# Will this change to a Trainium2 kernel pass its check?

The kernel runs 3 model parts in a row (dino, conformer, roberta) on the 8 cores of one Trainium2 chip. It is written with Tile and Bass and kept as a source tree under src/, which a build step joins into one file. The check builds it, runs it in the instruction-level simulator with the race detector on, and compares the outputs with a reference. The source before the change passes.

## The change

~~~diff
--- a/src/dino/ln1.py
+++ b/src/dino/ln1.py
@@ -4,6 +4,7 @@
 from src.dino.config import CHUNKS, D, EPS, KT
 from src.dino.traffic import to_pair
 HALF = KT // 2
+THIRD = D // 3
 class Chunk:
     def __init__(self, k, c, lease, banks):
         self.k, self.c, self.n = k, c, CHUNKS[c][1]
@@ -11,16 +12,23 @@
         rows = lease.tile([P, D], BF16, "rows", bufs=2)
         bank_of = lambda n: banks.tile([P, 8 * P], BF16, f"turned{len(self.banks)}")
         self.turns = Turn(k.prog, rows, self.norm, bank_of, features=lambda j: slice(j, D, KT))
+    def x(self, i):
+        if self.c == 0:
+            return self.k.xt0[i][:]
+        return self.k.xt[self.c - 1][0 : self.n, i * THIRD : (i + 1) * THIRD]
     def count(self, pieces=range(3)):
-        x = self.k.xt[self.c]
         for i in pieces:
-            self.norm.count(x[0 : self.n, i * 512 : (i + 1) * 512])
+            self.norm.count(self.x(i))
         if 2 in pieces:
             self.norm.aggregate()
     def scale(self):
         self.norm.invert(EXP)
     def normalize(self):
-        return self.turns.normalize(slice(0, D), self.k.xt[self.c][0 : self.n])
+        if self.c:
+            return self.turns.normalize(slice(0, D), self.k.xt[self.c - 1][0 : self.n])
+        for i in range(3):
+            last = self.turns.normalize(slice(i * THIRD, (i + 1) * THIRD), self.x(i))
+        return last
     def turn(self):
         self.banks = []
         for half in range(2):
--- a/src/dino/plan.py
+++ b/src/dino/plan.py
@@ -38,11 +38,12 @@
         x_in, ins, keep = self.areas["x_in"], self.ins, self.areas["keep"]
         packed = lambda name: weight(f"dino_{name}", ins[name], KT, packed=True)
         self.raw_q, self.raw_k, self.raw_v = packed("w_q"), packed("w_k"), packed("w_v")
-        self.xt = [x_in.tile([P, D], BF16, f"xt{c}") for c in range(NC)]
-        chunk = lambda c, i, n: fill(f"dino_x{c}", self.xt[c], (self.xt[c][0:n], ins["x"][i : i + n, :]))
-        cols = [slice(i * D // 3, (i + 1) * D // 3) for i in range(3)]
-        self.x0_loads = [fill(f"dino_x0_{i}", self.xt[0], (self.xt[0][:, c], ins["x"][0:P, c])) for i, c in enumerate(cols)]
-        x = self.x_loads = [None, *(chunk(c, *CHUNKS[c]) for c in range(1, NC))]
+        self.xt0 = [x_in.tile([P, D // 3], BF16, f"xt0_{i}") for i in range(3)]
+        self.xt = [x_in.tile([P, D], BF16, f"xt{c}") for c in range(1, NC)]
+        third = lambda i, t: fill(f"dino_x0_{i}", t, (t[:], ins["x"][0:P, i * D // 3 : (i + 1) * D // 3]))
+        chunk = lambda c, i, n, t: fill(f"dino_x{c}", t, (t[0:n], ins["x"][i : i + n, :]))
+        self.x0_loads = [third(i, t) for i, t in enumerate(self.xt0)]
+        x = self.x_loads = [None, *(chunk(c, *CHUNKS[c], t) for c, t in enumerate(self.xt, 1))]
         row = lambda name: ins[name][:]
         self.ln1_row = x_in.tile([2, D], BF16, "ln1_row")
         gain_bias = ((self.ln1_row[i : i + 1, :], row(n).unsqueeze(0)) for i, n in enumerate(("g_a", "b_a")))
--- a/src/dino/start.py
+++ b/src/dino/start.py
@@ -124,7 +124,7 @@
             chunks[c + 1].count(range(1, 3))
     def prefetch(self):
         k = self.k
-        k.areas["x_in"].end(*(f"xt{c}" for c in range(NC)), "ln1_row")
+        k.areas["x_in"].end(*(f"xt0_{i}" for i in range(3)), *(f"xt{c}" for c in range(1, NC)), "ln1_row")
         k.raw_q.end()
         k.raw_k.end()
         k.plan_late_loads()
~~~

## Review

The diff splits chunk 0's tile xt[0] into three tiles xt0_i and shifts the index of xt by one. Which lines in src/ still read xt, x0_loads, x_loads, or the area x_in, and do any still use the old indices?

~~~text
$ grep -rnE '\bxt\b|xt0|x0_loads|x_loads|x_in\b|"xt|dino_x' src
src/dino/start.py:23:    k.areas["x_in"].end()
src/dino/start.py:38:        k.stream.upto(k.x0_loads[-1])
src/dino/start.py:39:        k.stream.upto(k.x_loads[-1], behind=k.stream.sections[0])
src/dino/start.py:127:        k.areas["x_in"].end(*(f"xt{c}" for c in range(NC)), "ln1_row")
src/dino/plan.py:10:    Area("x_in", 23),
src/dino/plan.py:38:        x_in, ins, keep = self.areas["x_in"], self.ins, self.areas["keep"]
src/dino/plan.py:41:        self.xt = [x_in.tile([P, D], BF16, f"xt{c}") for c in range(NC)]
src/dino/plan.py:42:        chunk = lambda c, i, n: fill(f"dino_x{c}", self.xt[c], (self.xt[c][0:n], ins["x"][i : i + n, :]))
src/dino/plan.py:44:        self.x0_loads = [fill(f"dino_x0_{i}", self.xt[0], (self.xt[0][:, c], ins["x"][0:P, c])) for i, c in enumerate(cols)]
src/dino/plan.py:45:        x = self.x_loads = [None, *(chunk(c, *CHUNKS[c]) for c in range(1, NC))]
src/dino/plan.py:47:        self.ln1_row = x_in.tile([2, D], BF16, "ln1_row")
src/dino/plan.py:50:        self.bias_row, bias_row = lone_row("bias_row", x_in, [row("b_q"), row("b_k"), row("b_v")], HD)
src/dino/plan.py:54:        self.stream.plan(*self.x0_loads, ln1_row, x[1], self.raw_q, bias_row, self.raw_k, *x[2:], self.raw_v, self.vec_load)
src/dino/ln1.py:15:        x = self.k.xt[self.c]
src/dino/ln1.py:23:        return self.turns.normalize(slice(0, D), self.k.xt[self.c][0 : self.n])
src/schedule.py:56:        open_late(c, self.roberta.x_in)
src/schedule.py:58:        mlp_2(c, self.roberta.x_in, self.beside_mlp_2)
src/roberta/start.py:18:        k.transpose(ps[:, j, :], k.x_in[:, X, feat(1, 4 * g + j)])
src/roberta/start.py:29:    k.nc.vector.tensor_tensor(out=res[:], in0=k.x_in[:, X, :], in1=k.bo_row[:], op=ALU.add)
src/roberta/plan.py:8:    Area("x_in", 4),
src/roberta/plan.py:27:        self.x_in = self.areas["x_in"].tile([P, 2, D], BF16, "x_in")
src/conformer/mlp_1.py:74:    c.areas["x_in"].end()
src/conformer/plan.py:12:    Area("x_in", 8),
src/conformer/plan.py:54:        keep, x_in = self.areas["keep"], self.areas["x_in"]
src/conformer/plan.py:55:        self.xs = [x_in.tile([P, D], BF16, f"x_{j}") for j in range(SLOTS)]
~~~

The grep shows readers of self.k.xt in src/dino/ln1.py alone, both rewritten by the diff, and the area x_in of size 23 at src/dino/plan.py:10. What are the area sizes, NC's source, the fill calls, and the stream order in src/dino/plan.py?

~~~text
$ cat -n src/dino/plan.py | sed -n '1,75p'
1	import concourse.bass as bass
2	from src.common.arena import Area
3	from src.common.names import BF16, CORES, F32, P
4	from src.common.program import Layer
5	from src.common.stream import Load, Weight, fill, weight
6	from src.common.vectors import ColumnVectors, lone_row, rows_of
7	from src.dino.config import CHUNKS, COL_V, D, E, FH, FT, G, H, HD, KH, KN, KT, NC, NT, T, TG, TL
8	AREAS = (
9	    Area("keep", 13, whole=True),
10	    Area("x_in", 23),
11	    Area("ln1", 14),
12	    Area("attention", 74),
13	    Area("exps", 12),
14	    Area("exact", 22),
15	    Area("mlp", 48),
16	    Area("ln2", 6),
17	    Area("gates", 4, bufs=3),
18	    Area("down", 1, bufs=3),
19	    Area("turned_ps", banks=2),
20	    Area("qk_ps", banks=6, bufs=2),
21	    Area("attention_ps", banks=8),
22	    Area("mlp_ps", banks=8),
23	    Area("down_ps", banks=5, bufs=5),
24	    Area("rows_ps", banks=2, bufs=2),
25	)
26	FC = 512
27	NFC = FH // FC
28	FPC = FC // P
29	DR = 4
30	VW = E + 2
31	OUT_CHUNKS = ((0, 2, 0), (0, 2, 1), (2, 2, 0), (2, 2, 1), (4, 2, 0), (4, 2, 1))
32	WIDE = ("b_o", "ls_a", "g_m", "b_m", "b_down", "ls_m", "b_gate", "b_up")
33	class Dino(Layer):
34	    def __init__(self, prog, ins, out):
35	        super().__init__(prog, "dino", AREAS, ins, out)
36	        self.plan_loads()
37	    def plan_loads(self):
38	        x_in, ins, keep = self.areas["x_in"], self.ins, self.areas["keep"]
39	        packed = lambda name: weight(f"dino_{name}", ins[name], KT, packed=True)
40	        self.raw_q, self.raw_k, self.raw_v = packed("w_q"), packed("w_k"), packed("w_v")
41	        self.xt = [x_in.tile([P, D], BF16, f"xt{c}") for c in range(NC)]
42	        chunk = lambda c, i, n: fill(f"dino_x{c}", self.xt[c], (self.xt[c][0:n], ins["x"][i : i + n, :]))
43	        cols = [slice(i * D // 3, (i + 1) * D // 3) for i in range(3)]
44	        self.x0_loads = [fill(f"dino_x0_{i}", self.xt[0], (self.xt[0][:, c], ins["x"][0:P, c])) for i, c in enumerate(cols)]
45	        x = self.x_loads = [None, *(chunk(c, *CHUNKS[c]) for c in range(1, NC))]
46	        row = lambda name: ins[name][:]
47	        self.ln1_row = x_in.tile([2, D], BF16, "ln1_row")
48	        gain_bias = ((self.ln1_row[i : i + 1, :], row(n).unsqueeze(0)) for i, n in enumerate(("g_a", "b_a")))
49	        ln1_row = fill("ln1_row", self.ln1_row, *gain_bias).on(self.nc.scalar)
50	        self.bias_row, bias_row = lone_row("bias_row", x_in, [row("b_q"), row("b_k"), row("b_v")], HD)
51	        bias_row.on(self.nc.scalar)
52	        self.vec = ColumnVectors(self.nc, "dino", {name: rows_of(ins[name]) for name in WIDE})
53	        self.vec_load = self.vec.load(keep)
54	        self.stream.plan(*self.x0_loads, ln1_row, x[1], self.raw_q, bias_row, self.raw_k, *x[2:], self.raw_v, self.vec_load)
55	    def plan_late_loads(self):
56	        rank = self.prog.rank
57	        self.w_o = self._w_o()
58	        self.w_down = self._w_down(self.nc.sync.snap(rank % 2))
59	        self.gate, self.up = ([self._gate_up(name, c) for c in range(NFC)] for name in ("w_gate", "w_up"))
60	        rows = self.ins["x"][bass.ds(rank // 2 * TL, TL), :].rearrange("(g p) d -> p g d", g=G)
61	        own_x = fill("own_x", self.own_x, (self.own_x[:], rows))
62	        scale = fill("ls_row", self.ls_row, (self.ls_row[:], self.ins["ls_a"][:].partition_broadcast(P)))
63	        pairs = [w for pair in zip(self.gate, self.up) for w in pair]
64	        self.stream.plan(own_x, scale, *self.w_o, *pairs, self.w_down)
65	    def _gate_up(self, name, c):
66	        return weight(f"dino_{name}{c}", self.ins[name][:, c * FC : (c + 1) * FC], 3)
67	    def _w_o(self):
68	        w = self.ins["w_o"]
69	        third = w[:, :].rearrange("(m two s) n -> two s m n", s=HD, two=2)[:, P:HD]
70	        def thirds(m):
71	            return lambda t: [(t[i * E : (i + 1) * E], third[i, :, m : m + 2, :]) for i in range(2)]
72	        both = lambda r: lambda t: [(t[:, 0], w[r * HD : r * HD + P, :])]
73	        slots = [Load(f"w_oA{r}", [P, 1, D], both(r)) for r in range(CORES)]
74	        pairs = [Load(f"w_oB{m}", [P, 2, D], thirds(m)) for m in (0, 2)]
75	        return [*slots, *pairs]
~~~

The grep shows x0_loads and x_loads used at src/dino/start.py:38-39 and the area ended at lines 23 and 127. In what order do the counts, normalize calls and stream waits run, and when is x_in ended?

~~~text
$ cat -n src/dino/start.py | sed -n '1,70p'
1	from src.common.names import ALU, BF16, F32, P, spread_inner
2	from src.common.order import follow
3	from src.common.stream import BRISK, EASY, STEADY
4	from src.dino.config import (
5	    BIAS_K01, BIAS_Q01, BIAS_QK2, BIAS_V01, BIAS_V2, COL_K01, COL_Q01, COL_QK2, COL_V, E, EPS, HD, KT, NC, T,
6	)
7	from src.dino.guard import Judge, make_guard_constants, squares
8	from src.dino.ln1 import Chunk, store_params, turn_params
9	from src.dino.projections import EarlyV, Projection, finish_bias, project, project_bias, raw, scale_weights, swap_head2
10	V_FIRST = 3
11	def ln1_and_qk(k):
12	    k.nc.scalar.preload_act_table_set("natural_log_exp_and_others")
13	    with (
14	        k.areas["ln1"] as lease,
15	        k.areas["turned_ps"] as turn_ps,
16	        k.areas["qk_ps"] as qk_ps,
17	    ):
18	        sq = {n: lease.tile([P, T], BF16, f"sq_{n}") for n in ("q01", "k01", "qk2")}
19	        stage = Start(k, lease, turn_ps, qk_ps, sq)
20	        stage.begin()
21	        stage.chunks_and_projections()
22	        stage.judge()
23	    k.areas["x_in"].end()
24	class Start:
25	    def __init__(self, k, lease, turn_ps, qk_ps, sq):
26	        self.k, self.lease, self.turn_ps, self.qk_ps, self.sq = k, lease, turn_ps, qk_ps, sq
27	    def acc(self, name):
28	        return self.qk_ps.tile([P, 512], F32, name)
29	    def project(self, c, peer, *what):
30	        project(self.k, self.qk_ps, c, peer, *what)
31	    def warm(self, n, behind=None):
32	        first = self.k.prog.warm(1, self.spare)
33	        if behind is not None:
34	            follow(self.k.tc, first, behind, "spread over PE's wait")
35	        self.k.prog.warm(n - 1, self.spare)
36	    def begin(self):
37	        k = self.k
38	        k.stream.upto(k.x0_loads[-1])
39	        k.stream.upto(k.x_loads[-1], behind=k.stream.sections[0])
40	        k.prog.read_rank()
41	        k.consts.first()
42	        k.consts.epsilon(EPS)
43	        make_guard_constants(k)
44	        k.prog.warm(9, self.acc("q01")[:])
45	        params, self.spare = self.acc("k01"), self.acc("k01")[:]
46	        turn_params(k, params, k.ln1_row)
47	        self.chunks = [Chunk(k, c, self.lease, self.turn_ps) for c in range(NC)]
48	        first = self.chunks[0]
49	        self.warm(3)
50	        first.count()
51	        self.warm(2, first.norm.last)
52	        first.scale()
53	        self.warm(2, store_params(k, params))
54	        first.normalize()
55	        first.turn()
56	        first.store(0, on_act=True)
57	        first.store(1, on_act=True)
58	        first.send()
59	    def chunks_and_projections(self):
60	        k, nc, chunks = self.k, self.k.nc, self.chunks
61	        raw_q, raw_k = raw(k.raw_q), raw(k.raw_k)
62	        own_bias = lambda i, a, b: k.bias_row[:, i, a:b]
63	        k.bias_ps = self.acc("qk2")
64	        self.warm(3)
65	        chunks[1].count()
66	        self.warm(2, chunks[1].norm.last)
67	        project_bias(k, BIAS_Q01, 0, raw_q[:, :, 0:P], own_bias(0, 0, P))
68	        chunks[1].scale()
69	        scale_weights(k, COL_Q01, raw_q, HD, range(0, 3), nc.vector)
70	        chunks[1].normalize()
~~~

The plan lines show three equal thirds with the same total bytes, imports Area from src.common.arena, and start.py:54 calls first.normalize() before first.turn(). How does src/common/arena.py place a tile and end one by name, and does the name scheme matter?

~~~text
$ cat -n src/common/arena.py | sed -n '30,109p'
30	        self.tags = 0
31	    def grains(self, n):
32	        return -(-n // self.grain) * self.grain
33	    def take(self, n, who, high=False):
34	        n = self.grains(n)
35	        at = self.space.take(n, high)
36	        if at is None:
37	            raise MemoryError(f"{who} wants {n} bytes; free: {self.space.free}; taken:\n{self.map()}")
38	        self.taken[at] = n, who
39	        return at
40	    def give(self, at):
41	        n, _ = self.taken.pop(at)
42	        self.space.give(at, n)
43	    def map(self):
44	        return "\n".join(f"  {at:6d} {n:6d} {who}" for at, (n, who) in sorted(self.taken.items()))
45	    def place(self, at, shape, dtype, name, bufs=1, tag=None):
46	        self.tags += 1
47	        return self.pool.tile(shape, dtype, name=name, tag=tag or f"{name}.{self.tags}", bufs=bufs, offset=at)
48	class Arena:
49	    def __init__(self, tc, stack):
50	        size = free_sbuf_bytes_per_partition(tc) // GRAIN * GRAIN
51	        self.sbuf = Memory(stack.enter_context(tc.sbuf_pool(name="sbuf", bufs=1)), size, GRAIN)
52	        self.psum = Memory(stack.enter_context(tc.psum_pool(name="psum", bufs=1)), BANK * BANKS, BANK)
53	    def areas(self, layer, *areas):
54	        return {a.name: Lease(self.psum if a.banks else self.sbuf, layer, a) for a in areas}
55	class Area:
56	    def __init__(self, name, kib=0, banks=0, whole=False, bufs=1):
57	        self.name, self.banks, self.whole, self.bufs = name, banks, whole, bufs
58	        self.size = BANK * banks or 1024 * kib
59	class Ring:
60	    def __init__(self, at, size, bufs, tag):
61	        self.at, self.size, self.bufs, self.tag = at, size, bufs, tag
62	class Lease:
63	    def __init__(self, memory, layer, area):
64	        self.memory, self.area, self.name = memory, area, f"{layer} {area.name}"
65	        self.rings, self.used, self.at = {}, 0, None
66	    def tile(self, shape, dtype, name, tag=None, bufs=None):
67	        tag, bufs = tag or name, bufs or self.area.bufs
68	        if tag not in self.rings:
69	            size = self.memory.grains(bytes_of(shape, dtype))
70	            self.memory.tags += 1
71	            self.rings[tag] = Ring(self._take(size * bufs, tag), size, bufs, f"{self.name}.{tag}.{self.memory.tags}")
72	        ring = self.rings[tag]
73	        assert bytes_of(shape, dtype) <= ring.size, f"{name}: larger than the first tile of {ring.tag}"
74	        return self.memory.place(ring.at, shape, dtype, name, ring.bufs, ring.tag)
75	    def _take(self, n, tag):
76	        self.used += n
77	        if self.used > self.area.size:
78	            raise MemoryError(f"{self.name}: {self.used} bytes with {tag}, its plan says {self.area.size}")
79	        if not self.area.whole:
80	            return self.memory.take(n, f"{self.name}.{tag}")
81	        if self.at is None:
82	            self.at = self.memory.take(self.area.size, self.name)
83	        return self.at + self.used - n
84	    def end(self, *tags):
85	        if self.area.whole:
86	            assert not tags, "it ends as a whole"
87	            self.memory.give(self.at)
88	            self.rings, self.used, self.at = {}, 0, None
89	            return
90	        for tag in tags or list(self.rings):
91	            ring = self.rings.pop(tag)
92	            self.used -= ring.size * ring.bufs
93	            self.memory.give(ring.at)
94	    def __enter__(self):
95	        return self
96	    def __exit__(self, kind, *_):
97	        if kind is None:
98	            self.end()
99	class BankQueue:
100	    def __init__(self, psum):
101	        self.psum, self.at = psum, psum.take(BANK * BANKS, "banks")
102	        self.free = list(range(BANKS))
103	        self.held = {}
104	    def bank(self, shape, dtype=F32, n=1):
105	        free = self.free
106	        starts = [b for b in free if n == 1 or (b % 2 == 0 and b + 1 in free)]
107	        first = min(starts, key=lambda b: max(free.index(b + i) for i in range(n)))
108	        for i in range(n):
109	            free.remove(first + i)
~~~

The plan lines show fill imported from src.common.stream and self.stream.plan called at line 54, and start.py:38-39 calls upto with stream.sections[0]. How are fills issued, and on which queue?

~~~text
$ cat -n src/common/stream.py | sed -n '1,80p'
1	from src.common.names import BF16, P, bytes_of
2	from src.common.order import follow
3	RING = 8
4	EASY, STEADY, BRISK = 2, 3, 5
5	class Load:
6	    def __init__(self, name, shape, copies, tile=None):
7	        self.name, self.shape, self.copies, self.tile = name, list(shape), copies, tile
8	        self.kib = shape[0] * bytes_of(shape, BF16) // 1024
9	        self.at, self.loads, self.queue = None, [self], None
10	    def on(self, engine):
11	        self.queue = engine
12	        return self
13	    def place(self, sbuf):
14	        if self.tile is None:
15	            self.sbuf, self.at = sbuf, sbuf.take(bytes_of(self.shape, BF16), self.name, high=True)
16	            self.tile = sbuf.place(self.at, self.shape, BF16, self.name)
17	        return self.copies(self.tile)
18	    def end(self):
19	        self.sbuf.give(self.at)
20	        self.at = None
21	def fill(name, tile, *copies):
22	    return Load(name, tile.shape, lambda t: copies, tile)
23	class Weight:
24	    def __init__(self, name, loads, per, reads=0):
25	        self.name, self.loads, self.per = name, loads, per
26	        self.reads = [reads] * len(loads)
27	    def __call__(self, k, lo=0, n=None):
28	        i, j = divmod(k, self.per)
29	        load = self.loads[i]
30	        if load.at is None:
31	            raise ValueError(f"{load.name} is used before its load or after its end")
32	        part = load.tile[:, j, lo : lo + n if n else load.shape[2]]
33	        if self.reads[i]:
34	            self.reads[i] -= 1
35	            if self.reads[i] == 0:
36	                load.end()
37	        return part
38	    def tiles(self):
39	        return [load.tile for load in self.loads]
40	    def end(self):
41	        for load in self.loads:
42	            load.end()
43	def weight(name, src, per, packed=False, reads=0):
44	    rows, cols = src.shape
45	    order = "(p k) n -> p k n" if packed else "(k p) n -> p k n"
46	    loads = []
47	    for i in range(rows // (per * P)):
48	        part = src[i * per * P : (i + 1) * per * P, :].rearrange(order, p=P)
49	        loads.append(Load(f"{name}_{i}", [P, per, cols], lambda t, part=part: [(t[:], part)]))
50	    return Weight(name, loads, per, reads)
51	class Stream:
52	    def __init__(self, tc, sbuf):
53	        self.tc, self.nc, self.sbuf = tc, tc.nc, sbuf
54	        self.sems = [tc.alloc_semaphore(f"stream{i}") for i in range(RING)]
55	        self.todo, self.sections, self.issued = [], [], 0
56	        self.held = None
57	    def plan(self, *weights):
58	        for w in weights:
59	            self.todo += w.loads
60	    def hold(self, inst):
61	        self.held = inst
62	    def upto(self, weight, behind=None, depth=RING):
63	        self._run(self.todo.index(weight.loads[-1]) + 1, behind, depth)
64	    def run_kib(self, kib, behind=None, depth=RING):
65	        n = 0
66	        while kib > 0:
67	            kib -= self.todo[n].kib
68	            n += 1
69	        self._run(n, behind, depth)
70	    def _run(self, n, behind, depth):
71	        for _ in range(n):
72	            self._issue(self.todo.pop(0), self.held if behind is None else behind, depth)
73	            behind = self.held = None
74	    def _issue(self, load, behind, depth):
75	        sem = self.sems[self.issued % RING]
76	        self.issued += 1
77	        copies = load.place(self.sbuf)
78	        with self.tc.tile_critical(name=load.name, done={(sem, 16 * len(copies)): [load.tile]}) as section:
79	            for dst, src in copies:
80	                (load.queue or self.nc.sync).dma_start(out=dst, in_=src).then_inc(sem, 16)
~~~

The ln1.py hunk builds Turn(k.prog, rows, ...) and now calls turns.normalize three times for chunk 0, where one call stood before. Where are Turn and its normalize, and who else calls them or the norm's last instruction?

~~~text
$ grep -rnE 'class Turn|class .*Norm|def normalize|\.normalize\(|Turn\(|norm\.last|def count|def aggregate|def invert|KT =|^NC|^CHUNKS|^D\b|^D,' src
src/dino/config.py:4:D = 1536
src/dino/config.py:5:KT = D // P
src/dino/config.py:18:CHUNKS = ((0, P), (P, P), (2 * P, P), (3 * P, P), (4 * P, E))
src/dino/config.py:19:NC = len(CHUNKS)
src/dino/start.py:51:        self.warm(2, first.norm.last)
src/dino/start.py:54:        first.normalize()
src/dino/start.py:66:        self.warm(2, chunks[1].norm.last)
src/dino/start.py:70:        chunks[1].normalize()
src/dino/start.py:113:        chunks[c].normalize()
src/dino/attention.py:37:    def normalize(self, safe, groups, read_all_first):
src/dino/attention.py:101:                pair_normal = sec.normalize(k.safe[:, 3:4], pair_groups(k), True)
src/dino/attention.py:115:        for _ in sec.normalize(k.safe[:, 2:3], head2_groups(k), False):
src/dino/ln1.py:13:        self.turns = Turn(k.prog, rows, self.norm, bank_of, features=lambda j: slice(j, D, KT))
src/dino/ln1.py:14:    def count(self, pieces=range(3)):
src/dino/ln1.py:22:    def normalize(self):
src/dino/ln1.py:23:        return self.turns.normalize(slice(0, D), self.k.xt[self.c][0 : self.n])
src/common/norm.py:14:    def count(self, *chunks):
src/common/norm.py:19:    def aggregate(self):
src/common/norm.py:23:    def invert(self, how):
src/common/norm.py:33:    def invert_root(self):
src/common/norm.py:59:    def normalize(self, out, x):
src/common/order.py:20:    def count(self, name):
src/common/vectors.py:30:    def count(self, vector):
src/common/turns.py:7:class Turn:
src/common/turns.py:16:    def normalize(self, cols, x):
src/common/turns.py:17:        return self.moments.normalize(self.rows[0 : self.n, cols], x)
src/common/turns.py:38:        self.normalize(run_of(*spans[1]), x_of(*spans[1]))
src/common/turns.py:45:                    self.normalize(run_of(*spans[i + 2]), x_of(*spans[i + 2]))
src/common/turns.py:60:                self.normalize(run_of(at, n), x_of(at, n))
src/common/turns.py:67:        self.normalize(run_of(*span), x_of(*span))
src/common/softmax.py:24:    def invert(self):
src/roberta/norm.py:6:class Norm:
src/roberta/norm.py:19:    def normalize(self, ch):
src/roberta/norm.py:24:            self.turn = Turn(
src/roberta/norm.py:28:        return self.turn.normalize(col(ch), self.z[:, col(ch)])
src/roberta/norm.py:47:        m.normalize(out[:, b], z[:, b])
src/roberta/config.py:6:D = 1024
src/roberta/steps.py:80:            "n": lambda: norm.normalize(n),
src/conformer/norm.py:8:def counted(c, x):
src/conformer/norm.py:16:    return Turn(c.prog, rows, m, lambda n: c.acc(f"turned_{name}", BF16), dst_of, affine, func=func)
(44 lines in all)
~~~

Arena takes space per tag; with D = 1536 (config.py:4), three thirds sum to one old tile. Stream._issue (stream.py:78) passes done with load.tile, so each x0 fill now names its own tile. What do the following lines do with sem, depth and behind?

~~~text
$ cat -n src/common/stream.py | sed -n '74,100p'
74	    def _issue(self, load, behind, depth):
75	        sem = self.sems[self.issued % RING]
76	        self.issued += 1
77	        copies = load.place(self.sbuf)
78	        with self.tc.tile_critical(name=load.name, done={(sem, 16 * len(copies)): [load.tile]}) as section:
79	            for dst, src in copies:
80	                (load.queue or self.nc.sync).dma_start(out=dst, in_=src).then_inc(sem, 16)
81	        if behind is not None:
82	            follow(self.tc, section, behind, "the stream moves on behind this")
83	        if load.queue:
84	            return
85	        if depth < RING and len(self.sections) >= depth:
86	            follow(self.tc, section, self.sections[-depth], "leave room for instructions and exchanges")
87	        self.sections.append(section)
~~~

The grep placed Turn at src/common/turns.py:7 and its normalize at lines 16-17, writing rows[0:n, cols]. How does rows get its bytes, and what does turn read?

~~~text
$ cat -n src/common/turns.py | sed -n '1,70p'
1	from src.common.matmul import copy, scale_and_shift, turn_tiles
2	from src.common.names import ACTF, P
3	def plain(k):
4	    return slice(k * P, (k + 1) * P)
5	def run_of(k, n):
6	    return slice(k * P, (k + n) * P)
7	class Turn:
8	    def __init__(
9	        self, prog, rows, moments, bank_of, dst_of=None, affine=None, features=plain, done_with=None, func=ACTF.Identity
10	    ):
11	        self.nc, self.n = prog.nc, moments.n
12	        self.ident = prog.consts.ident[0 : self.n, 0 : self.n]
13	        self.rows, self.moments, self.bank_of, self.dst_of = rows, moments, bank_of, dst_of
14	        self.affine, self.features, self.done_with, self.func = affine, features, done_with, func
15	        self.turned, self.last_in_bank = {}, {}
16	    def normalize(self, cols, x):
17	        return self.moments.normalize(self.rows[0 : self.n, cols], x)
18	    def turn(self, ks):
19	        bank = self.bank_of(len(ks))
20	        for i, k in enumerate(ks):
21	            self.turned[k] = bank[:, i * P : i * P + self.n]
22	            self.last_in_bank[k] = bank if k == ks[-1] else None
23	        src = lambda k: self.rows[0 : self.n, self.features(k)]
24	        turn_tiles(self.nc, self.turned.get, src, self.ident, ks)
25	        return bank
26	    def read(self, k, on_act):
27	        gain, shift = self.affine(k)
28	        on_act = on_act or self.func != ACTF.Identity
29	        scale_and_shift(self.nc, self.dst_of(k), self.turned[k], gain, shift, on_act, self.func)
30	        if self.done_with and self.last_in_bank[k] is not None:
31	            self.done_with(self.last_in_bank[k])
32	    def read_bank(self, bank, dst, on_act):
33	        tiles = bank.rearrange("p (i t) -> p i t", t=P)[:, 0 : dst.shape[1], 0 : self.n]
34	        return copy(self.nc, dst, tiles, on_act)
35	    def in_step(self, x_of, blocks, use=None):
36	        spans = block_spans(blocks)
37	        self._block(spans[0], x_of)
38	        self.normalize(run_of(*spans[1]), x_of(*spans[1]))
39	        for i, (at, n) in enumerate(spans):
40	            if i + 1 < len(blocks):
41	                self._turn(spans[i + 1])
42	            for k in range(at, at + n):
43	                self.read(k, blocks[i][1])
44	                if k == at and i + 2 < len(blocks):
45	                    self.normalize(run_of(*spans[i + 2]), x_of(*spans[i + 2]))
46	            if use:
47	                for k in range(at, at + n):
48	                    use(k)
49	    def ahead(self, x_of, blocks, use):
50	        spans = block_spans(blocks)
51	        self._block(spans[0], x_of)
52	        self._block(spans[1], x_of)
53	        self._read(spans[0], blocks[0][1])
54	        self._use(spans[0], use)
55	        for i in range(2, len(spans)):
56	            at, n = spans[i]
57	            if i == len(spans) - 2:
58	                n += spans[-1][1]
59	            if i < len(spans) - 1:
60	                self.normalize(run_of(at, n), x_of(at, n))
61	            self._turn(spans[i])
62	        for span, (_, on_act) in zip(spans[1:], blocks[1:]):
63	            self._read(span, on_act)
64	        for span in spans[1:]:
65	            self._use(span, use)
66	    def _block(self, span, x_of):
67	        self.normalize(run_of(*span), x_of(*span))
68	        self._turn(span)
69	    def _turn(self, span):
70	        self.turn(range(span[0], sum(span)))
~~~

The grep placed the moments' count, aggregate, invert and normalize in src/common/norm.py from line 14 to 59. How does each pick its engine, index its statistics and set last, when the input is a whole [P, 512] tile and normalize is called three times?

~~~text
$ cat -n src/common/norm.py | sed -n '1,75p'
1	from src.common.names import ACTF, ALU, F32, I32, P
2	SQRT, POW, EXP, NEWTON = "sqrt", "pow", "exp", "newton"
3	RSQRT_MAGIC = float(0x5F1FFFF9)
4	RSQRT_C1, RSQRT_K1 = 2.38924456, 0.703952253
5	RSQRT_ALPHA = RSQRT_K1 * RSQRT_K1
6	RSQRT_SIGMA = 4.0 / (RSQRT_K1 * RSQRT_ALPHA) ** 2
7	class Moments:
8	    def __init__(self, prog, lease, chunks, eps, rows=P):
9	        self.nc, self.consts, self.lease, self.eps, self.n = prog.nc, prog.consts, lease, eps, rows
10	        self.stats = lease.tile([P, chunks, 6], F32, "stats", tag=f"stats{chunks}", bufs=2)
11	        self.chunks = 0
12	    def small(self, name, dtype=F32, width=1, bufs=2):
13	        return self.lease.tile([P, width], dtype, name, bufs=bufs)[0 : self.n]
14	    def count(self, *chunks):
15	        for x in chunks:
16	            self.last = self.nc.vector.bn_stats(out=self.stats[0 : self.n, self.chunks, :], in_=x)
17	            self.chunks += 1
18	        return self.last
19	    def aggregate(self):
20	        mv = self.small("mv", width=2, bufs=3)
21	        self.nc.vector.bn_aggr(out=mv, in_=self.stats[0 : self.n, 0 : self.chunks, :].rearrange("p a b -> p (a b)"))
22	        self.mean, self.var = mv[:, 0:1], mv[:, 1:2]
23	    def invert(self, how):
24	        {SQRT: self._by_sqrt, POW: self._by_pow, EXP: self._by_exp, NEWTON: self._by_newton}[how]()
25	    def finish(self, how):
26	        self.aggregate()
27	        self.invert(how)
28	        return self
29	    def root(self, var=None, scale=1.0):
30	        self.ve = self.small("ve", bufs=3)
31	        var = self.var if var is None else var
32	        self.nc.scalar.activation(self.ve, var, ACTF.Sqrt, bias=self.consts.epsilon(self.eps)[0 : self.n], scale=scale)
33	    def invert_root(self):
34	        self.rstd = self.small("rs", bufs=3)
35	        self.nc.vector.reciprocal(self.rstd, self.ve)
36	    def _by_sqrt(self):
37	        self.root()
38	        self.invert_root()
39	    def _by_exp(self):
40	        self.rstd = self.small("rs", bufs=3)
41	        self.nc.scalar.activation(self.rstd, self.var, ACTF.Ln, bias=self.consts.epsilon(self.eps)[0 : self.n])
42	        self.nc.scalar.activation(self.rstd, self.rstd, ACTF.Exp, scale=-0.5)
43	    def _by_pow(self):
44	        ve, self.rstd = self.small("ve", bufs=3), self.small("rs", bufs=3)
45	        self.nc.vector.tensor_scalar(ve, self.var, self.eps, None, ALU.add)
46	        self.nc.gpsimd.tensor_tensor(out=self.rstd, in0=ve, in1=self.consts.minus_half[0 : self.n], op=ALU.pow)
47	    def _by_newton(self):
48	        nc = self.nc
49	        v, t, w, t2 = (self.small(f"rs_{name}") for name in ("v", "t", "w", "t2"))
50	        y, y0 = self.small("rs_y"), self.small("rs_y0", I32)
51	        guess = y0.bitcast(F32)
52	        nc.vector.tensor_scalar(v, self.var, self.eps, RSQRT_SIGMA, ALU.add, ALU.mult)
53	        nc.vector.tensor_scalar(y0, v.bitcast(I32), -0.5, RSQRT_MAGIC, ALU.mult, ALU.add)
54	        nc.vector.scalar_tensor_tensor(out=t, in0=guess, scalar=guess, in1=v, op0=ALU.mult, op1=ALU.mult)
55	        nc.vector.scalar_tensor_tensor(out=w, in0=t, scalar=-RSQRT_C1, in1=guess, op0=ALU.add, op1=ALU.mult)
56	        nc.vector.scalar_tensor_tensor(out=t2, in0=w, scalar=w, in1=v, op0=ALU.mult, op1=ALU.mult)
57	        nc.vector.scalar_tensor_tensor(out=y, in0=t2, scalar=-3.0 / RSQRT_ALPHA, in1=w, op0=ALU.add, op1=ALU.mult)
58	        self.rstd = y
59	    def normalize(self, out, x):
60	        return self.nc.vector.tensor_scalar(out, x, self.mean, self.rstd, ALU.subtract, ALU.mult)
61	    def scale_centred(self, out, x, gain):
62	        return self.nc.vector.scalar_tensor_tensor(out, x, self.mean, gain, op0=ALU.subtract, op1=ALU.mult)
63	    def finish_scaled(self, out, scaled, shift):
64	        return self.nc.vector.scalar_tensor_tensor(out, scaled, self.rstd, shift, op0=ALU.mult, op1=ALU.add)
~~~

norm.py:59-60 puts normalize on nc.vector, and stream.py:75 reuses 8 semaphores, so the ninth planned load (dino_x2) shares one with x0_0; hazards: that shared count, lost serialisation of thirds, rows read by turns. Where does lib/ define tile_critical's done waits?

~~~text
$ grep -rnE 'def tile_critical|done: |done\.items|done_sems|critical.*(sem|done)|(sem|done).*critical' lib/concourse
(library or docs, not printed)
~~~

The grep pointed to lib/concourse/tile_rust.pyi, lines 849-854, where tile_critical takes done. When a semaphore and its count recur, as for dino_x0_0 and dino_x2 on one ring slot, does the section wait for the earlier done?

~~~text
$ cat -n lib/concourse/tile_rust.pyi | sed -n '845,924p'
(library or docs, not printed)
~~~

Those lines did not show it: the signature holds no rule for a repeated semaphore. Still open is dino_x2 reusing the semaphore of x0_0 from stream.py:75. Do lines in docs/ state how done counts accumulate and what a later section on the same semaphore waits for?

~~~text
$ grep -rnE 'done=|done\b.*(semaphore|section|count)|(semaphore|section).*\bdone\b|tile_critical' docs
(library or docs, not printed)
~~~

The docs grep pointed to programming-models/02-tile.md:147 and 261: done values count from section entry, sections may share a semaphore, and Tile's clock tracks done semaphores. The wait a later section gets was not shown, so that hazard stays partly open. Does the changed kernel pass, and does dino_x2 on the semaphore of x0_0 race?

## Verdict

1. Chunk 0's tile becomes three; xt then starts at chunk 1. ln1.py:15 and 23 were the readers of xt outside plan.py in the grep; both are rewritten with index c - 1, and plan.py enumerates from 1, so loads and reads agree.
2. Memory: a tag takes its own bytes (arena.py:68-71). With D = 1536, three thirds equal the old tile, so the area's use is unchanged. prefetch names the new tags; arena.py:90-93 gives each back. Closed.
3. Load waits: stream.py:78 lists load.tile in done. Three fills formerly named one tile; now each third has its own, and each count or normalize reads the third whose fill it names. Closed.
4. Normalize: norm.py:60 issues three vector writes into disjoint columns of rows. turns.py:23 reads rows with stride KT, across all three; start.py:54-55 traces all writes first, and Tile likely orders the reads behind them, as rows stays one tile.
5. Greatest risk: stream.py:75 gives the ninth load, dino_x2, the semaphore of x0_0, and separate tiles may remove a wait between the thirds. The docs let sections with done= share a semaphore, with values counted from each section's entry. The load order and semaphore numbers do not change. The exact wait of a later section was not read, so this stays open, but it likely holds.
6. Outcome: likely passes.

Forecast: passes.

## The check

~~~text
tile_stack_dino_conformer_roberta_b.py: 47 modules, 3412 lines
Relative error of output 0 in the simulator: 2.994e-03
Relative error of output 1 in the simulator: 4.724e-03
Relative error of output 2 in the simulator: 7.090e-03
1 passed
~~~

## What the pass rests on

The check passed with three outputs in tolerance; it did not show why, nor the wait that a later section on a shared semaphore gets. The earlier docs grep pointed to 02-tile.md:118-160. How are waits on a shared semaphore made?

~~~text
$ cat -n docs/trainium-docs/programming-models/02-tile.md | sed -n '116,166p'
(library or docs, not printed)
~~~

02-tile.md:157 showed that, for a semaphore listed in done=, Tile holds back a section's increment until the section before it on that semaphore has reached its full count, which closes the hazard of dino_x2 on the semaphore of x0_0. The buffer choice is left: one tag per third. The docs grep pointed to lines 86-89 on users of a tile; when does a tile sharing a tag's slot wait?

~~~text
$ cat -n docs/trainium-docs/programming-models/02-tile.md | sed -n '56,112p'
(library or docs, not printed)
~~~

Line 127 of src/dino/start.py ends tags of x_in by name; does a patch that shares one slot also need the release changed?

~~~text
$ cat -n src/dino/start.py | sed -n '104,140p'
104	        self.project(3, False, "q01", "k01")
105	        self.step(4)
106	        scale_weights(k, COL_V, raw(k.raw_v), HD, range(KT), nc.vector)
107	        self.prefetch()
108	        self.project(2, True, "q01", "k01")
109	        self.project(1, False, "qk2")
110	        self.project(3, True, "q01", "k01")
111	    def step(self, c):
112	        k, nc, chunks = self.k, self.k.nc, self.chunks
113	        chunks[c].normalize()
114	        chunks[c].turn()
115	        chunks[c].store(0, on_act=True)
116	        if c + 1 < NC:
117	            chunks[c + 1].count(range(0, 1))
118	        else:
119	            k.own_side = nc.vector.snap(nc.vector.partition_id() % 2)
120	            k.peer_side = nc.vector.snap(1 - k.own_side)
121	        chunks[c].store(1, on_act=False)
122	        chunks[c].send()
123	        if c + 1 < NC:
124	            chunks[c + 1].count(range(1, 3))
125	    def prefetch(self):
126	        k = self.k
127	        k.areas["x_in"].end(*(f"xt0_{i}" for i in range(3)), *(f"xt{c}" for c in range(1, NC)), "ln1_row")
128	        k.raw_q.end()
129	        k.raw_k.end()
130	        k.plan_late_loads()
131	        k.stream.upto(k.w_o[2], behind=k.chunk_stored, depth=EASY)
132	        k.stream.upto(k.gate[0], depth=STEADY)
133	        k.stream.upto(k.gate[1], depth=BRISK)
134	    def judge(self):
135	        k, nc = self.k, self.k.nc
136	        scratch = self.turn_ps.tile([P, 512], F32, "turned0")
137	        judge = Judge(k, self.turn_ps.tile([P, 512], F32, "turned1"), scratch)
138	        def check(what, tiles):
139	            squares(k, self.sq[what], {"q01": k.q01, "k01": k.k01, "qk2": k.qk2}[what], tiles)
140	            judge.norms(what, self.sq[what], tiles)
~~~

02-tile.md:61-62 showed rules for tiles placed with offset=, among them a compile stop for an instruction whose input tile and output tile lie on the same bytes; start.py:127 ends the three tags by name, so with a shared tag that line must change too. Does the changed kernel need bytes of its own for each third, because normalize of one waits for counts of all?

The tag of its own that each xt0_i has in x_in makes arena.py:68-71 take separate bytes for each third. With one shared tag xt0 and one buffer, the fill of xt0_1 must wait until the last reader of xt0_0, the normalize from ln1.py, is finished. That normalize needs the mean (norm.py:60), which bn_aggr forms from the counts of all three thirds, including xt0_1. The wait becomes a circle, so the build should likely fail in Tile's scheduler.

~~~diff
--- a/src/dino/plan.py
+++ b/src/dino/plan.py
@@ -38,7 +38,7 @@
         x_in, ins, keep = self.areas["x_in"], self.ins, self.areas["keep"]
         packed = lambda name: weight(f"dino_{name}", ins[name], KT, packed=True)
         self.raw_q, self.raw_k, self.raw_v = packed("w_q"), packed("w_k"), packed("w_v")
-        self.xt0 = [x_in.tile([P, D // 3], BF16, f"xt0_{i}") for i in range(3)]
+        self.xt0 = [x_in.tile([P, D // 3], BF16, f"xt0_{i}", tag="xt0") for i in range(3)]
         self.xt = [x_in.tile([P, D], BF16, f"xt{c}") for c in range(1, NC)]
         third = lambda i, t: fill(f"dino_x0_{i}", t, (t[:], ins["x"][0:P, i * D // 3 : (i + 1) * D // 3]))
         chunk = lambda c, i, n, t: fill(f"dino_x{c}", t, (t[0:n], ins["x"][i : i + n, :]))
--- a/src/dino/start.py
+++ b/src/dino/start.py
@@ -124,7 +124,7 @@
             chunks[c + 1].count(range(1, 3))
     def prefetch(self):
         k = self.k
-        k.areas["x_in"].end(*(f"xt0_{i}" for i in range(3)), *(f"xt{c}" for c in range(1, NC)), "ln1_row")
+        k.areas["x_in"].end("xt0", *(f"xt{c}" for c in range(1, NC)), "ln1_row")
         k.raw_q.end()
         k.raw_k.end()
         k.plan_late_loads()
~~~

A deadlock should likely be reported by Tile's scheduler at the build, before the 8 cores run: the fill of xt0_1 would wait for the slot of xt0_0, whose last normalize waits for the count of xt0_1.

~~~text
tile_stack_dino_conformer_roberta_b.py: 47 modules, 3412 lines
E   concourse.bass_interp.DeadlockException: Deadlock detected!
E   Tile xt0_1_103 (needed by I-26864, InstRemoteWaitInc from src/common/stream.py:78) is waiting for a slot of tag 'dino x_in.xt0.1' of pool 'sbuf' (bufs=1); all of that tag's slots are held by xt0_0_102.
E   If the tiles on a line above must be live at the same time, raise bufs= for their tag or give some of them another tag.
E   If tiles on the same bytes must be live at the same time, give one of them other bytes, for example with offset= or a larger ring window.
Core 0 deadlocked waiting for tile slot xt0_1_103 (space=SB, bytes=131072, tag=Some("dino x_in.xt0.1_sbuf_95")) in I-26864
(cores stuck: [0]; every core's waits and its program are in check.log)
1 failed
~~~

## Why

In src/dino/plan.py, the tiles xt0_0, xt0_1 and xt0_2 each take their own tag in x_in, so src/common/arena.py:68-71 gives each third separate bytes. Chunk 0 needs all three at once: bn_aggr in src/common/norm.py:21 takes the counts of every third, and each normalize (norm.py:60) uses the resulting mean while still reading its own third. The changed kernel passed; with one shared tag and one buffer, Tile's scheduler stopped the build, with xt0_1 waiting for the slot held by xt0_0. The message names that holder, not the mean; the runs isolate neither this link nor the semaphore shared by dino_x0_0 and dino_x2 (src/common/stream.py:75). In these runs, thirds that stay in use until a mean over all of them exists held on separate bytes and failed on one shared slot.

Read before the verdict: src/dino/plan.py:1-75, src/dino/start.py:1-70, src/common/arena.py:30-109, src/common/stream.py:1-80, src/common/stream.py:74-100, src/common/turns.py:1-70, src/common/norm.py:1-75, lib/concourse/tile_rust.pyi:845-924.
